# Will this change to a Trainium2 kernel pass its check?

The kernel runs 3 model parts in a row (pe, gru, lumina) on the 8 cores of one Trainium2 chip. It is written with Tile and Bass and kept as a source tree under src/, which a build step joins into one file. The check builds it, runs it in the instruction-level simulator with the race detector on, and compares the outputs with a reference. The source before the change passes.

## The change

~~~diff
--- a/src/lumina/attention.py
+++ b/src/lumina/attention.py
@@ -1,46 +1,20 @@
 from concourse import mybir
 from src.common import attend
-from src.lumina import config as c
 AF = mybir.ActivationFunctionType
 def heads(t):
     r = t["lrope"]
-    return ((r[0:64, 0, :], r[0:64, 1, :], 0, 0), (r[64:128, 0, :], r[64:128, 1, :], 64, 0), (r[0:64, 2, :], t["lk2"][:, :], 0, 1))
-def score(nc, a, t, s, u, hs):
-    s.ro.wait(nc.tensor, 1 if hs[0] == 0 else 3)
-    s.vs.wait(nc.tensor, 2 if u else 0)
-    for h in hs:
-        q, keys, _, _ = heads(t)[h]
-        last = nc.tensor.matmul(a.bank(3 * u + h, 256), lhsT=q[:, 128 * u : 128 * u + 128], rhs=keys, start=True, stop=True)
-    s.s.up(last)
-def maxima(nc, a, t, s, u, hs, n):
-    s.s.wait(nc.vector, n + 1)
-    for h in hs:
-        with nc.allow_low_precision("a maximum rounded to bfloat16 is subtracted from every key alike"):
-            s.nm.up(nc.vector.tensor_reduce(out=t["lnmx"][:, u, h : h + 1], in_=a.bank(3 * u + h, 256), axis=attend.AX.X, op=attend.ALU.max, negate=True))
-def turn_maxima(nc, a, t, k, s):
-    s.nm.wait(nc.tensor, 6)
-    s.ro.wait(nc.tensor, 3)
+    return (r[0:64, 0, :], r[0:64, 1, :]), (r[64:128, 0, :], r[64:128, 1, :]), (r[0:64, 2, :], t["lk2"][:, :])
+def scores(nc, a, t, s, h):
+    s.ro.wait(nc.tensor, 1 if h < 2 else 3)
+    q, keys = heads(t)[h]
     for u in range(2):
-        for h, (_, _, p, slot) in enumerate(heads(t)):
-            last = nc.tensor.transpose(a.bank_bf(6, 128, rows=slice(p, p + 1), at=256 * slot + 128 * u), t["lnmx"][:, u, h : h + 1], k.ident)
-    s.nt.up(last)
-def store_maxima(nc, a, t, s):
-    s.nt.wait(nc.vector, 1)
-    nc.vector.tensor_copy(t["lnmT"][0:1, :, :].rearrange("p n q -> p (n q)"), a.bank_bf(6, 512, rows=slice(0, 1)))
-    s.mt.up(nc.vector.tensor_copy(t["lnmT"][64:65, 0, :], a.bank_bf(6, 256, rows=slice(64, 65))))
-def scores(nc, a, t, s, h):
-    q, keys, p, slot = heads(t)[h]
-    for u in range(2):
-        nc.tensor.matmul(a.bank(h, 256, at=256 * u), lhsT=keys[:, 128 * u : 128 * u + 128], rhs=q, start=u == 0, stop=False, skip_group_check=True)
-    s.mt.wait(nc.tensor, 1)
-    neg = t["lnmT"][p : p + 1, slot, :].unsqueeze(1).broadcast_to([1, 2, 256])
-    last = nc.tensor.matmul(a.bank(h).rearrange("p (u q) -> p u q", u=2), lhsT=t["ones"][p : p + 1, :], rhs=neg, start=False, stop=True, skip_group_check=True)
+        last = nc.tensor.matmul(a.bank(h, 256, at=256 * u), lhsT=keys[:, 128 * u : 128 * u + 128], rhs=q, start=True, stop=True)
     if h:
         s.st2.up(last)
 def exponentials(nc, a, t, s, i):
     s.st2.wait(nc.scalar, i + 1)
     src, hs = (a.bank(0, 1024), slice(0, 2)) if i == 0 else (a.bank(2), slice(2, 3))
-    s.ex.up(nc.scalar.activation(t["lP"][:, hs, :, :].rearrange("p h u q -> p (h u q)"), src, AF.Exp, scale=c.SCALE))
+    s.ex.up(nc.scalar.activation(t["lP"][:, hs, :, :].rearrange("p h u q -> p (h u q)"), src, AF.Exp, bias=t["lsb"][:, 1:2], scale=t["lsb"][:, 0:1]))
 def weigh(nc, a, t, s, h):
     s.ex.wait(nc.tensor, 1 if h < 2 else 2)
     s.vs.wait(nc.tensor, 2)
--- /dev/null
+++ b/src/lumina/attention_true_max.py
@@ -0,0 +1,34 @@
+from concourse import mybir
+from src.common import attend
+from src.lumina import config as c
+from src.lumina.attention import OUT, heads
+AF = mybir.ActivationFunctionType
+def load_flag(nc, t):
+    return nc.values_load(t["lflag"][0:1, 0:1], min_val=0, max_val=1)
+def again(tc, a, t, k, flag):
+    with tc.If(flag != 0, preferred_fallthrough_block=False):
+        for h in range(3):
+            head(tc.nc, a, t, k, h)
+def head(nc, a, t, k, h):
+    q, keys = heads(t)[h]
+    for u in range(2):
+        ps = a.bank(0, 256)
+        nc.tensor.matmul(ps, lhsT=q[:, 128 * u : 128 * u + 128], rhs=keys, start=True, stop=True)
+        with nc.allow_low_precision("a maximum rounded to bfloat16 is subtracted from every key alike"):
+            nc.vector.tensor_reduce(out=t["lnmx"][:, 0:1], in_=ps, axis=attend.AX.X, op=attend.ALU.max, negate=True)
+        row = a.bank_bf(1, 128, rows=slice(0, 1))
+        nc.tensor.transpose(row, t["lnmx"][:, 0:1], k.ident)
+        nc.vector.tensor_copy(t["lnmT"][0:1, 128 * u : 128 * u + 128], row)
+    for u in range(2):
+        ps = a.bank(2, 256)
+        nc.tensor.matmul(ps, lhsT=keys[:, 128 * u : 128 * u + 128], rhs=q, start=True, stop=False)
+        nc.tensor.matmul(ps, lhsT=t["ones"][0:1, :], rhs=t["lnmT"][0:1, :], start=False, stop=True)
+        nc.scalar.activation(t["lP"][:, h, u, :], ps, AF.Exp, scale=c.SCALE)
+    bank, at, out, sums, slot = OUT[h]
+    for u in range(2):
+        v = (0, 64, 192)[h]
+        nc.tensor.matmul(a.bank(bank, 256, at=at), lhsT=t["lV"][:, u, v : v + 128], rhs=t["lP"][:, h, u, :], start=u == 0, stop=u == 1)
+    rc = t["lrc"][out, slot, :]
+    nc.vector.reciprocal(rc, a.bank(bank, 256, rows=sums, at=at))
+    attend.weigh(nc, t["lsend"][out, slot, :, :].rearrange("p r i -> p (r i)"), a.bank(bank, 256, rows=out, at=at), rc)
+
--- /dev/null
+++ b/src/lumina/bound.py
@@ -0,0 +1,27 @@
+from concourse import mybir
+from src.lumina import config as c
+ALU = mybir.AluOpType
+AX = mybir.AxisListType
+PER_SQUARE = c.SCALE * c.HEAD / 2 * (1 + 1 / 64)
+LIMIT = 21.5 / PER_SQUARE
+def squares(nc, t, s, stream, tk):
+    v = nc.vector
+    for ticket in tk["lg"]:
+        stream.need(v, ticket)
+    g = t["lgp"]
+    s.lq.wait(v, s.lq.up(v.tensor_tensor(out=g[:, :], in0=g[:, :], in1=g[:, :], op=ALU.mult)))
+    with nc.allow_low_precision("a bound, with a margin of 1/64"):
+        s.lq.wait(v, s.lq.up(v.tensor_reduce(out=t["lgs"][:, 0:2], in_=g[:, :].rearrange("p (h d) -> p h d", h=2), axis=AX.X, op=ALU.max)))
+        s.ls.up(v.tensor_tensor(out=t["lgs"][:, 2:3], in0=t["lgs"][:, 0:1], in1=t["lgs"][:, 1:2], op=ALU.add))
+def spread(nc, a, t, s):
+    s.ls.wait(nc.tensor, 1)
+    s.lp.up(nc.tensor.matmul(a.bank(3, 1, at=120), lhsT=t["ones"][0:1, :], rhs=t["lgs"][:, 2:3], start=True, stop=True))
+def store(nc, a, t, s):
+    v, sb = nc.vector, t["lsb"]
+    s.lp.wait(v, 1)
+    s.lb.wait(v, s.lb.up(v.tensor_copy(sb[:, 2:3], a.bank(3, 1, at=120))))
+    s.lb.wait(v, s.lb.up(v.tensor_scalar(sb[:, 3:4], sb[:, 2:3], LIMIT, None, ALU.is_le)))
+    s.lb.up(v.tensor_scalar(sb[:, 0:1], sb[:, 3:4], c.SCALE, None, ALU.mult))
+    s.lb.up(v.scalar_tensor_tensor(sb[:, 1:2], sb[:, 2:3], -PER_SQUARE, sb[:, 3:4], ALU.mult, ALU.mult))
+    s.lf2.up(v.tensor_scalar(t["lflag"][:, :], sb[0:1, 2:3], LIMIT, None, ALU.is_gt))
+
--- a/src/lumina/load.py
+++ b/src/lumina/load.py
@@ -14,6 +14,7 @@
         k["lqkv"].append(stream.load(sp, t["lwraw"][:, :, 192 * m : 192 * m + 192], ins[name].rearrange("(c p) n -> p c n", p=128)))
     k["lg"] = [stream.load(sp, t["lgrow"][row : row + 1, 64 * j : 64 * j + 64], ins[f"lumina_g_{x}n"][:].partition_broadcast(1))
                for row, halves in enumerate(("qq", "kk", "qk")) for j, x in enumerate(halves)]
+    k["lg"] += [stream.load(sp, t["lgp"][:, 64 * j : 64 * j + 64], ins[f"lumina_g_{x}n"][:].partition_broadcast(1)) for j, x in enumerate("qk")]
     k["lcs"] = [x for j, name in enumerate(("lumina_cos", "lumina_sin")) for x in rope.load(stream, sp, ins[name], t["lcs"], j, ((0, 2),))]
     return k
 def mlp_down(nc, t, ins, stream):
--- a/src/lumina/plan.py
+++ b/src/lumina/plan.py
@@ -1,4 +1,4 @@
-from src.common.arena import BF, F32
+from src.common.arena import BF, F32, I32
 EARLY = {
     "w_mod": ("A", 0, (128, 12, 1152), BF),
     "modv": ("D", 14336, (65, 384), F32),
@@ -20,6 +20,10 @@
     "lraw": ("D", 4000, (128, 12), F32),
     "lmv": ("D", 4064, (128, 4), F32),
     "lbv": ("D", 64512, (1, 192), BF),
+    "lgp": ("D", 64256, (1, 128), BF),
+    "lgs": ("D", 3008, (1, 4), BF),
+    "lsb": ("D", 2944, (128, 4), F32),
+    "lflag": ("D", 2976, (1, 1), I32),
     "lwqkv": ("D", 31744, (128, 6, 576), BF),
 }
 PLAN = {
@@ -48,8 +52,8 @@
     "lV": ("B", 16256, (128, 2, 320), BF),
     "lP": ("B", 17536, (128, 3, 2, 256), BF),
     "lln": ("B", 59392, (128, 768), F32),
-    "lnmx": ("B", 20640, (128, 2, 4), BF),
-    "lnmT": ("B", 20672, (128, 2, 256), BF),
+    "lnmx": ("B", 20640, (128, 4), BF),
+    "lnmT": ("B", 20672, (128, 256), BF),
     "lrc": ("B", 21696, (128, 3, 256), F32),
     "lsend": ("B", 24768, (128, 2, 8, 32), BF),
     "lrecv": ("B", 25792, (128, 2, 8, 32), BF),
--- a/src/lumina/sections.py
+++ b/src/lumina/sections.py
@@ -3,7 +3,7 @@
 from src.lumina import attention, ln, mlp, proj, qkv
 def attend(tc, a, t, k, stream, tk):
     nc = tc.nc
-    s = Sems(tc, "la", own="sd fin", pe="pj pv ms s nt st2 po", act="q0 lr rs ex ln rc", dve="h2 on vs sq qg tt ro nm mt")
+    s = Sems(tc, "la", own="sd fin", pe="pj pv ms st2 po", act="q0 lr rs ex ln rc", dve="h2 on vs sq qg tt ro")
     done = {}
     a.used.clear()
     with tc.tile_critical(name="lumina_attention", done=done):
@@ -13,9 +13,6 @@
             qkv.values(nc, a, t, s, u)
         qkv.means_and_turns(nc, a, t, k, s, (0, 1))
         qkv.means_and_turns(nc, a, t, k, s, (2,))
-        for u, hs in ((0, (0, 1)), (1, (0, 1)), (0, (2,)), (1, (2,))):
-            attention.score(nc, a, t, s, u, hs)
-        attention.turn_maxima(nc, a, t, k, s)
         for h in range(3):
             attention.scores(nc, a, t, s, h)
         for h in range(3):
@@ -39,9 +36,6 @@
             qkv.store_values(nc, a, t, s, u)
         qkv.turn(nc, a, t, s, (0, 1))
         qkv.turn(nc, a, t, s, (2,))
-        for n, (u, hs) in enumerate(((0, (0, 1)), (1, (0, 1)), (0, (2,)), (1, (2,)))):
-            attention.maxima(nc, a, t, s, u, hs, n)
-        attention.store_maxima(nc, a, t, s)
         attention.divide(nc, a, t, s)
         close(nc, a, s, done, "dve act pe", [(s.sd, ["lsend"])])
 def project(tc, a, t, k, stream, tk):
--- a/src/pe/mlp_section.py
+++ b/src/pe/mlp_section.py
@@ -1,12 +1,12 @@
 from src.common.sems import Sems, close
 from src.gru import drive
 from src.gru import load as gru_load
-from src.lumina import fold, mod, tables
+from src.lumina import bound, fold, mod, tables
 from src.lumina import load as l_load
 from src.pe import mlp
 def section(tc, a, t, k, ins, stream, tk, every):
     nc = tc.nc
-    s = Sems(tc, "pm", own="ge y fin", pe="mt gt bt lt up dn", act="ld", dve="mc bs lf lw lc fy se")
+    s = Sems(tc, "pm", own="ge y fin", pe="mt gt bt lt lp up dn", act="ld", dve="mc bs lf lw lc fy se lq ls lb lf2")
     done = {}
     a.used.clear()
     with tc.tile_critical(name="pe_mlp", done=done):
@@ -24,10 +24,11 @@
             if m == 20:
                 tables.transpose(nc, a, t, k, s)
                 fold.head_vectors(nc, a, t, k, s, stream, tk)
+                bound.spread(nc, a, t, s)
                 mod.columns(nc, a, t, k, s, stream, row)
             if m == 24:
                 fold.biases(nc, a, t, s, stream, tk)
-        for sem in (s.lc, s.mc, s.bs):
+        for sem in (s.lc, s.mc, s.bs, s.lf2):
             sem.wait(nc.tensor, 1)
         for n in range(2):
             mlp.down_g(nc, a, t, s, stream, tk, n)
@@ -35,9 +36,11 @@
             mlp.gelu(nc, a, t, s, m)
             if m == 14:
                 tables.duplicate(nc, t, s, stream, tk)
+        bound.squares(nc, t, s, stream, tk)
         tables.store(nc, a, t, s)
         mod.store_columns(nc, a, t, s)
         fold.store(nc, a, t, s)
+        bound.store(nc, a, t, s)
         fold.projections(nc, t, s, stream, tk)
         drive.selectors(nc, t, k, s)
         for n in range(2):
--- a/src/schedule.py
+++ b/src/schedule.py
@@ -6,6 +6,7 @@
 from src.gru import out as gru_out
 from src.gru import section as gru_section
 from src.gru.plan import PLAN as GRU_PLAN
+from src.lumina import attention_true_max as l_true_max
 from src.lumina import mod, sections
 from src.lumina import out as l_out
 from src.lumina.plan import EARLY as LUMINA_EARLY
@@ -42,8 +43,11 @@
                     body=lambda: gru_section.section(tc, a, t, k, ins, stream, tk, every))
     tc.no_sync_barrier()
     to_first(tc, pe_out.sends_e(t, y0[1]) + gru_out.sends(t, y1), [y0[1][:, :], y1[:, :]], "y1")
-    sections.attend(tc, a, t, k, stream, tk)
-    exchange.scatter(tc, [(t["lrecv"][:, :, :, :], t["lsend"][:, :, :, :])], "R p n S i -> S p n R i")
+    flag = l_true_max.load_flag(nc, t)
+    def before_heads():
+        sections.attend(tc, a, t, k, stream, tk)
+        l_true_max.again(tc, a, t, k, flag)
+    exchange.scatter(tc, [(t["lrecv"][:, :, :, :], t["lsend"][:, :, :, :])], "R p n S i -> S p n R i", before_heads)
     sections.project(tc, a, t, k, stream, tk)
     arrived = exchange.gather(tc, t["lh2_all"][:, :, :, :], t["lh2_own"][:, :, :], "R p q i -> S p R q i")
     for store in (*pe_out.store(nc, y0, outs[0], pid == 0), nc.sync.dma_start(out=outs[1][:, :], in_=y1[:, :], cond=pid == 0)):
~~~

## Review

The change replaces the per-row maximum in Lumina attention by a bound, adds four early tiles in region D, new semaphores and a conditional exact path. src/schedule.py sets the order of sections. In what order are the sections, scatter and PE attention placed there, and when are early tiles of region D placed?

~~~text
$ cat -n src/schedule.py | sed -n '1,55p'
1	from src.common import exchange, order
2	from src.common.arena import BF, Arena
3	from src.common.consts import Consts
4	from src.common.first import to_first
5	from src.common.stream import Stream
6	from src.gru import out as gru_out
7	from src.gru import section as gru_section
8	from src.gru.plan import PLAN as GRU_PLAN
9	from src.lumina import mod, sections
10	from src.lumina import out as l_out
11	from src.lumina.plan import EARLY as LUMINA_EARLY
12	from src.lumina.plan import PLAN as LUMINA_PLAN
13	from src.pe import attention_true_max, back, front, load, mlp_section
14	from src.pe import out as pe_out
15	from src.pe.plan import PLAN as PE_PLAN
16	def run(tc, ins, outs):
17	    nc = tc.nc
18	    pid = nc.sync.partition_id()
19	    a = Arena(nc)
20	    k = Consts(tc, a)
21	    t = a.place(PE_PLAN)
22	    a.place(LUMINA_EARLY)
23	    a.place(GRU_PLAN)
24	    a.place(LUMINA_PLAN)
25	    nc.vector.memset(t["ones"][:, :], 1.0)
26	    nc.vector.memset(t["V"][:, :, 64:128], 1.0)
27	    k.early(nc)
28	    stream = Stream(tc)
29	    def before_mix():
30	        tk = front.section(tc, a, t, k, ins, stream)
31	        tc.no_sync_barrier()
32	        load.own_rows(nc, t, ins, nc.gpsimd.partition_id())
33	        attention_true_max.again(tc, a, t, k)
34	        return tk
35	    tk = exchange.scatter(tc, [(t["recv_g"][:, :, :], t["send_g"][:, :, :]), (t["recv_e"][:, :, :], t["send_e"][:, :, :])], body=before_mix)
36	    back.section(tc, a, t, k, ins, stream, tk)
37	    every = mod.gather(tc, t)
38	    mlp_section.section(tc, a, t, k, ins, stream, tk, every)
39	    y0, y1 = pe_out.buffers(nc), gru_out.buffer(nc)
40	    to_first(tc, pe_out.sends_g(t, y0[0]), [y0[0][:, :]], "y0")
41	    exchange.gather(tc, t["hn_all"][:, :, :, :], t["hn_own"][:, :, :], "R p q i -> S p R q i", hold=True,
42	                    body=lambda: gru_section.section(tc, a, t, k, ins, stream, tk, every))
43	    tc.no_sync_barrier()
44	    to_first(tc, pe_out.sends_e(t, y0[1]) + gru_out.sends(t, y1), [y0[1][:, :], y1[:, :]], "y1")
45	    sections.attend(tc, a, t, k, stream, tk)
46	    exchange.scatter(tc, [(t["lrecv"][:, :, :, :], t["lsend"][:, :, :, :])], "R p n S i -> S p n R i")
47	    sections.project(tc, a, t, k, stream, tk)
48	    arrived = exchange.gather(tc, t["lh2_all"][:, :, :, :], t["lh2_own"][:, :, :], "R p q i -> S p R q i")
49	    for store in (*pe_out.store(nc, y0, outs[0], pid == 0), nc.sync.dma_start(out=outs[1][:, :], in_=y1[:, :], cond=pid == 0)):
50	        order.behind(tc, store, arrived, "output stores run beside lumina's MLP, not beside its exchanges")
51	    sections.feed_forward(tc, a, t, k, stream, tk)
52	    exchange.scatter(tc, [(t["lpr"][:, u, :], t[f"lps{u}"][:, :]) for u in range(2)], "R (S i) f -> S (R i) f")
53	    sections.finish(tc, a, t, k)
54	    l_out.send(tc, t)
55	    l_out.store(nc, t, outs[2])
~~~

src/lumina/plan.py holds the offsets that the change edits. Which Lumina tiles lie in region D, and which intervals do they take around bytes 2944 to 3016 and 64256 to 64512?

~~~text
$ cat -n src/lumina/plan.py | sed -n '1,68p'
1	from src.common.arena import BF, F32
2	EARLY = {
3	    "w_mod": ("A", 0, (128, 12, 1152), BF),
4	    "modv": ("D", 14336, (65, 384), F32),
5	    "bmod": ("D", 64512, (65, 384), BF),
6	    "lvrow": ("D", 18688, (12, 128), BF),
7	    "condb": ("D", 18944, (128, 12), BF),
8	    "lwraw": ("C", 0, (128, 12, 576), BF),
9	    "lgrow": ("C", 13824, (3, 128), BF),
10	    "lcs": ("C", 14080, (128, 2, 2, 32), BF),
11	    "lcsdup": ("C", 14336, (128, 2, 2, 128), BF),
12	    "modrow": ("C", 15360, (72, 128), F32),
13	    "cosL": ("C", 15872, (128, 256), BF),
14	    "sinL": ("D", 18944, (128, 256), BF),
15	    "modT": ("D", 15104, (128, 72), F32),
16	    "scaleT": ("D", 15392, (128, 72), F32),
17	    "modb": ("D", 15680, (128, 72), BF),
18	    "lbias": ("D", 3904, (128, 16), F32),
19	    "lgv": ("D", 3968, (128, 4), F32),
20	    "lraw": ("D", 4000, (128, 12), F32),
21	    "lmv": ("D", 4064, (128, 4), F32),
22	    "lbv": ("D", 64512, (1, 192), BF),
23	    "lwqkv": ("D", 31744, (128, 6, 576), BF),
24	}
25	PLAN = {
26	    "lw_oa": ("A", 0, (128, 8, 1536), BF),
27	    "lw_ob": ("A", 24576, (128, 4, 1536), BF),
28	    "lw_gate": ("A", 36864, (128, 12, 512), BF),
29	    "lw_up": ("A", 49152, (128, 12, 512), BF),
30	    "lw_down": ("C", 0, (128, 4, 1536), BF),
31	    "mod2": ("D", 4096, (128, 384), F32),
32	    "mod3": ("D", 5632, (128, 384), F32),
33	    "mod4": ("D", 7168, (128, 384), F32),
34	    "mod5": ("D", 8704, (128, 384), F32),
35	    "lt32": ("D", 10240, (128, 384), F32),
36	    "lxm": ("D", 11776, (128, 384), F32),
37	    "lh1": ("D", 13312, (128, 384), BF),
38	    "hn_own": ("B", 0, (128, 6, 32), BF),
39	    "hn_all": ("C", 12288, (128, 8, 6, 32), BF),
40	    "hn2": ("B", 3456, (128, 6, 256), BF),
41	    "lqg": ("B", 6528, (128, 3, 256), BF),
42	    "lsq": ("B", 8064, (128, 3, 256), BF),
43	    "lq0": ("B", 9600, (128, 3, 256), BF),
44	    "lrs": ("B", 11136, (128, 3, 256), BF),
45	    "ltmp": ("B", 12672, (128, 3, 256), BF),
46	    "lrope": ("B", 14208, (128, 3, 256), BF),
47	    "lk2": ("B", 15744, (64, 256), BF),
48	    "lV": ("B", 16256, (128, 2, 320), BF),
49	    "lP": ("B", 17536, (128, 3, 2, 256), BF),
50	    "lln": ("B", 59392, (128, 768), F32),
51	    "lnmx": ("B", 20640, (128, 2, 4), BF),
52	    "lnmT": ("B", 20672, (128, 2, 256), BF),
53	    "lrc": ("B", 21696, (128, 3, 256), F32),
54	    "lsend": ("B", 24768, (128, 2, 8, 32), BF),
55	    "lrecv": ("B", 25792, (128, 2, 8, 32), BF),
56	    "lrb": ("B", 26816, (128, 4, 32), BF),
57	    "lmodh": ("B", 27648, (128, 384), F32),
58	    "lh2": ("B", 29184, (128, 384), BF),
59	    "lh2_own": ("B", 29952, (128, 12, 32), BF),
60	    "lh2_all": ("B", 30720, (128, 8, 12, 32), BF),
61	    "lsg": ("B", 36864, (128, 4, 256), F32),
62	    "lhid": ("B", 40960, (128, 4, 256), BF),
63	    "lps0": ("B", 43008, (128, 1536), BF),
64	    "lps1": ("B", 46080, (128, 1536), BF),
65	    "lpr": ("B", 49152, (128, 2, 1536), BF),
66	    "lout": ("B", 55296, (128, 2, 1536), BF),
67	    "ly": ("B", 64512, (128, 384), BF),
68	}
~~~

The lumina plan shows that bmod and lbv start at D 64512, where lgp would end (64256 plus 128 times 2 bytes), and lbias starts at D 3904. Which PE tiles cover D 2944 to 3016 and D 64256 to 64512?

~~~text
$ cat -n src/pe/plan.py | sed -n '1,65p'
1	from src.common.arena import BF, F32, I32
2	PLAN = {
3	    "x": ("A", 0, (128, 10, 1024), BF),
4	    "hT": ("A", 20480, (128, 8, 1280), BF),
5	    "wraw": ("A", 40960, (128, 3, 8, 128), BF),
6	    "wqkv": ("A", 47104, (128, 3, 8, 128), BF),
7	    "hrow0": ("A", 53248, (128, 1024), BF),
8	    "hrow1": ("A", 55296, (128, 1024), BF),
9	    "hrow2": ("D", 30720, (128, 1024), BF),
10	    "qk0": ("A", 57344, (128, 2, 1280), BF),
11	    "csrow": ("A", 62464, (128, 2, 10, 32), BF),
12	    "w_down": ("A", 0, (128, 32, 1024), BF),
13	    "w_up0": ("B", 0, (128, 8, 2048), BF),
14	    "w_up1": ("B", 32768, (128, 8, 2048), BF),
15	    "w_o": ("C", 0, (128, 8, 1024), BF),
16	    "csdup": ("D", 19456, (128, 2, 10, 128), BF),
17	    "vec": ("D", 3136, (128, 48), F32),
18	    "gain": ("D", 3328, (128, 8), F32),
19	    "bqk": ("D", 3872, (128, 2), BF),
20	    "gb_a": ("D", 3424, (128, 2, 8), BF),
21	    "mv": ("D", 3456, (128, 16, 2), F32),
22	    "rs": ("D", 3584, (128, 16), F32),
23	    "beff": ("D", 3648, (128, 4), F32),
24	    "raw": ("D", 3680, (128, 2, 12), F32),
25	    "ksm": ("D", 3776, (128, 8), F32),
26	    "fm": ("D", 3808, (128, 8), F32),
27	    "flag": ("D", 3840, (1, 1), I32),
28	    "fmx": ("D", 2912, (128, 2, 3), F32),
29	    "cosT": ("D", 4096, (128, 1280), BF),
30	    "sinT": ("D", 6656, (128, 1280), BF),
31	    "QA": ("D", 9216, (128, 1280), BF),
32	    "QB": ("D", 11776, (128, 1280), BF),
33	    "KA": ("D", 28160, (128, 1280), BF),
34	    "KB": ("D", 61440, (128, 1280), BF),
35	    "V": ("D", 14336, (128, 10, 192), BF),
36	    "bvrow": ("D", 18176, (1, 128), BF),
37	    "bvraw": ("D", 18432, (1, 128), BF),
38	    "sq0": ("D", 25600, (128, 512), BF),
39	    "sq1": ("D", 26624, (128, 512), BF),
40	    "rope_tmp": ("D", 32768, (128, 2, 512), BF),
41	    "PT": ("D", 19456, (128, 3, 1024), BF),
42	    "nmx": ("D", 27648, (128, 10, 2), BF),
43	    "rc": ("D", 30720, (128, 2, 256), F32),
44	    "cl": ("D", 32768, (128, 2, 256), F32),
45	    "send_g": ("D", 34816, (128, 8, 96), BF),
46	    "send_e": ("D", 36352, (128, 8, 64), BF),
47	    "recv_g": ("D", 37376, (128, 8, 96), BF),
48	    "recv_e": ("D", 38912, (128, 8, 64), BF),
49	    "xo_g": ("D", 39936, (96, 1024), BF),
50	    "xo_e": ("D", 41984, (128, 512), BF),
51	    "bc_g": ("D", 43008, (128, 4, 1024), BF),
52	    "bc_e": ("D", 51200, (128, 4, 512), BF),
53	    "xb_g": ("D", 55296, (96, 1024), F32),
54	    "xb_e": ("D", 59392, (128, 512), F32),
55	    "h2T": ("D", 61440, (128, 8, 160), BF),
56	    "ones": ("D", 64000, (128, 128), BF),
57	    "vrow": ("D", 64256, (48, 128), BF),
58	    "hid": ("D", 4096, (128, 32, 160), BF),
59	    "bb_g": ("D", 19456, (96, 1024), F32),
60	    "bb_e": ("D", 23552, (128, 512), F32),
61	    "h2_g": ("D", 25600, (96, 1024), BF),
62	    "h2_e": ("D", 27648, (128, 512), BF),
63	    "y_g": ("D", 28672, (96, 1024), BF),
64	    "y_e": ("D", 30720, (128, 512), BF),
65	}
~~~

The change puts new semaphores into src/pe/mlp_section.py. In what order do the engines run there, and what precedes bound.squares, bound.spread and bound.store on each engine?

~~~text
$ cat -n src/pe/mlp_section.py | sed -n '1,45p'
1	from src.common.sems import Sems, close
2	from src.gru import drive
3	from src.gru import load as gru_load
4	from src.lumina import fold, mod, tables
5	from src.lumina import load as l_load
6	from src.pe import mlp
7	def section(tc, a, t, k, ins, stream, tk, every):
8	    nc = tc.nc
9	    s = Sems(tc, "pm", own="ge y fin", pe="mt gt bt lt up dn", act="ld", dve="mc bs lf lw lc fy se")
10	    done = {}
11	    a.used.clear()
12	    with tc.tile_critical(name="pe_mlp", done=done):
13	        tk |= gru_load.small(nc, t, ins, stream)
14	        row = stream.load(nc.sync, t["modrow"][:, :], every.rearrange("r o (c p) -> (r o c) p", p=128))
15	        s.up.wait(nc.sync, mlp.M // 2)
16	        tk |= gru_load.w_in(nc, t, ins, stream)
17	        s.up.wait(nc.sync, mlp.M)
18	        tk |= gru_load.weights(nc, t, ins, stream)
19	        s.lw.wait(nc.sync, 1)
20	        s.bt.wait(nc.sync, 1)
21	        tk |= l_load.mlp_down(nc, t, ins, stream)
22	        for m in range(mlp.M):
23	            mlp.up(nc, a, t, s, stream, tk, m)
24	            if m == 20:
25	                tables.transpose(nc, a, t, k, s)
26	                fold.head_vectors(nc, a, t, k, s, stream, tk)
27	                mod.columns(nc, a, t, k, s, stream, row)
28	            if m == 24:
29	                fold.biases(nc, a, t, s, stream, tk)
30	        for sem in (s.lc, s.mc, s.bs):
31	            sem.wait(nc.tensor, 1)
32	        for n in range(2):
33	            mlp.down_g(nc, a, t, s, stream, tk, n)
34	        for m in range(mlp.M):
35	            mlp.gelu(nc, a, t, s, m)
36	            if m == 14:
37	                tables.duplicate(nc, t, s, stream, tk)
38	        tables.store(nc, a, t, s)
39	        mod.store_columns(nc, a, t, s)
40	        fold.store(nc, a, t, s)
41	        fold.projections(nc, t, s, stream, tk)
42	        drive.selectors(nc, t, k, s)
43	        for n in range(2):
44	            mlp.finish(nc, a, t, s, "g", n)
45	        close(nc, a, s, done, "dve act pe", [(s.ge, ["hid", 0, 2]), (s.y, ["y_g"])], [every])
~~~

lgp shares D 64256 to 64512 with vrow of the PE plan, while 2944 to 3016 lies free between fmx and vec. Open hazards: vrow reuse, PE at m 20 waiting for squares behind every gelu, bank 3 column 120, flag order. On which engines do up, gelu and down_g in src/pe/mlp.py run and wait?

~~~text
$ cat -n src/pe/mlp.py | sed -n '1,42p'
1	from concourse import mybir
2	from src.pe import config as c
3	from src.pe.proj import OWN, bc
4	AF = mybir.ActivationFunctionType
5	ALU = mybir.AluOpType
6	M = c.HIDDEN // 128
7	UP_BANKS = (0, 1, 4, 5)
8	LATE = 16
9	ORDER = tuple(range(LATE, M)) + tuple(range(LATE))
10	def up(nc, a, t, s, stream, tk, m):
11	    pe = nc.tensor
12	    half, at = m // 16, 128 * (m % 16)
13	    if m % 16 == 0:
14	        for ticket in tk["w_up", half]:
15	            stream.need(pe, ticket)
16	    s.ge.wait(pe, m - 3)
17	    ps = a.bank(UP_BANKS[m % 4], 160)
18	    for ch in range(c.K):
19	        last = pe.matmul(ps, lhsT=t[f"w_up{half}"][:, ch, at : at + 128], rhs=t["h2T"][:, ch, :], start=ch == 0, stop=ch == c.K - 1)
20	    s.up.up(last)
21	def gelu(nc, a, t, s, m):
22	    s.up.wait(nc.scalar, m + 1)
23	    s.ge.up(nc.scalar.activation(t["hid"][:, m, :], a.bank(UP_BANKS[m % 4], 160), AF.Gelu_apprx_tanh, bias=t["vec"][:, 16 + m : 17 + m]))
24	def down_g(nc, a, t, s, stream, tk, n):
25	    for i, m in enumerate(ORDER):
26	        s.ge.wait(nc.tensor, m + 1)
27	        stream.need(nc.tensor, tk["w_down"][m // 4])
28	        last = nc.tensor.matmul(a.bank(2 + n, rows=slice(0, 96)), lhsT=t["hid"][:, m, 0:96], rhs=t["w_down"][:, m, 512 * n : 512 * n + 512], start=i == 0, stop=i == M - 1)
29	    s.dn.up(last)
30	def down_e(nc, a, t, i):
31	    m = ORDER[i]
32	    for n in range(2):
33	        last = nc.tensor.matmul(a.bank(6, rows=slice(64 * n, 64 * n + 64)), lhsT=t["hid"][:, m, 96:160], rhs=t["w_down"][:, m, 512 * n : 512 * n + 512], start=i == 0, stop=i == M - 1)
34	    return last
35	def finish(nc, a, t, s, own, n=0):
36	    rows, cols = slice(0, OWN[own]), slice(512 * n, 512 * n + 512)
37	    if own == "g":
38	        s.dn.wait(nc.vector, n + 1)
39	    tmp = t["bb_" + own][:, cols]
40	    s.fy.up(nc.vector.tensor_tensor(out=tmp, in0=a.bank(2 + n if own == "g" else 6, rows=rows), in1=bc(t, own, 2)[:, cols], op=ALU.mult))
41	    s.fy.wait(nc.vector, s.fy.count())
42	    s.y.up(nc.vector.tensor_tensor(out=t["y_" + own][:, cols], in0=t["xb_" + own][:, cols], in1=tmp, op=ALU.add))
~~~

The section file calls fold.head_vectors at m 20, immediately before the new bound.spread. Which banks and columns do head_vectors, biases, store and projections use, and on which engines and tickets do they wait?

~~~text
$ cat -n src/lumina/fold.py | sed -n '1,36p'
1	from concourse import mybir
2	from src.lumina import config as c
3	ALU = mybir.AluOpType
4	BIASES = ((0, 0, 128, 0), (1, 192, 128, 0), (2, 128, 64, 0), (2, 320, 64, 64))
5	def head_vectors(nc, a, t, k, s, stream, tk):
6	    for ticket in tk["lg"]:
7	        stream.need(nc.tensor, ticket)
8	    s.gt.up(nc.tensor.transpose(a.bank_bf(3, 4, at=160)[:, 0:3], t["lgrow"][:, :], k.ident[0:3, 0:3]))
9	def biases(nc, a, t, s, stream, tk):
10	    s.mc.wait(nc.tensor, 1)
11	    for ticket in tk["lqkv"]:
12	        stream.need(nc.tensor, ticket)
13	    for col, at, m, p in BIASES:
14	        for ch in range(c.K):
15	            last = nc.tensor.matmul(a.bank(3, 1, rows=slice(p, p + m), at=100 + col), lhsT=t["lwraw"][:, ch, at : at + m], rhs=t["modb"][:, ch : ch + 1], start=ch == 0, stop=ch == c.K - 1, skip_group_check=True)
16	    for ch in range(c.K):
17	        last = nc.tensor.matmul(a.bank(3, 192, rows=slice(0, 1), at=256), lhsT=t["modb"][:, ch : ch + 1], rhs=t["lwraw"][:, ch, 384:576], start=ch == 0, stop=ch == c.K - 1, skip_group_check=True)
18	    s.bt.up(last)
19	def store(nc, a, t, s):
20	    s.bt.wait(nc.vector, 1)
21	    s.gt.wait(nc.vector, 1)
22	    nc.vector.tensor_copy(t["lgv"][:, 0:3], a.bank_bf(3, 4, at=160)[:, 0:3])
23	    nc.vector.tensor_copy(t["lbias"][:, 0:3], a.bank(3, 3, at=100))
24	    s.bs.up(nc.vector.tensor_copy(t["lbv"][:, :], a.bank(3, 192, rows=slice(0, 1), at=256)))
25	def projections(nc, t, s, stream, tk):
26	    v = nc.vector
27	    for ticket in tk["lqkv"]:
28	        stream.need(v, ticket)
29	    s.mc.wait(v, 1)
30	    for q in range(c.K1):
31	        s.lf.up(v.tensor_scalar(t["lwqkv"][:, q, :], t["lwraw"][:, q, :], t["scaleT"][:, 12 + q : 13 + q], None, ALU.mult))
32	    for q in range(c.K1):
33	        s.lf.wait(v, q + 1)
34	        out = t["lwqkv"][:, q, :]
35	        last = v.scalar_tensor_tensor(out, t["lwraw"][:, 6 + q, :], t["scaleT"][:, 18 + q : 19 + q], out, ALU.mult, ALU.add)
36	    s.lw.up(last)
~~~

The section file calls mod.columns right after the point where the change puts bound.spread, and store_columns before bound.store. Which banks and columns do these use, and on which waits?

~~~text
$ cat -n src/lumina/mod.py | sed -n '1,44p'
1	from concourse import mybir
2	from src.common import exchange
3	from src.common.arena import F32
4	from src.lumina import config as c
5	AF = mybir.ActivationFunctionType
6	ALU = mybir.AluOpType
7	def turn_cond(nc, a, t, k, s, stream, tk):
8	    stream.need(nc.tensor, tk["cond"])
9	    s.ct.up(nc.tensor.transpose(a.bank_bf(6, 12), t["lvrow"][:, :], k.ident[0:12, 0:12]))
10	def product(nc, a, t, s, stream, tk, chunks):
11	    s.cs.wait(nc.tensor, 1)
12	    for ch in chunks:
13	        stream.need(nc.tensor, tk["w_mod"][ch // 4])
14	        for n in range(3):
15	            last = nc.tensor.matmul(a.bank(7, c.W, rows=slice(32 * n, 32 * n + 1)), lhsT=t["condb"][:, ch : ch + 1], rhs=t["w_mod"][:, ch, c.W * n : c.W * n + c.W], start=ch == 0, stop=False)
16	    if ch == c.K - 1:
17	        s.md.up(last)
18	def silu(nc, a, t, s):
19	    s.ct.wait(nc.scalar, 1)
20	    s.cs.up(nc.scalar.activation(t["condb"][:, :], a.bank_bf(6, 12), AF.Silu))
21	def bias(nc, a, t, s, stream, tk):
22	    for n in range(3):
23	        row = slice(32 * n, 32 * n + 1)
24	        stream.need(nc.tensor, tk["b_mod"][n])
25	        last = nc.tensor.matmul(a.bank(7, c.W, rows=row), lhsT=t["ones"][row, 0:1], rhs=t["bmod"][row, :], start=False, stop=True)
26	    s.mb.up(last)
27	def store(nc, a, t, s):
28	    s.mb.wait(nc.scalar, 1)
29	    for n in range(3):
30	        row = slice(32 * n, 32 * n + 1)
31	        s.mv.up(nc.scalar.copy(t["modv"][row, :], a.bank(7, c.W, rows=row)))
32	def gather(tc, t):
33	    every = tc.nc.dram_tensor("mod_all", [8, 3, c.W], F32)
34	    exchange.gather(tc, every[:, :, :], t["modv"][0:65:32, :], "R p f -> S R p f")
35	    return every[:, :, :]
36	def columns(nc, a, t, k, s, stream, ticket):
37	    stream.need(nc.tensor, ticket)
38	    s.mt.up(nc.tensor.transpose(a.bank(3, 72), t["modrow"][:, :], k.ident32[0:72, 0:72]))
39	def store_columns(nc, a, t, s):
40	    s.mt.wait(nc.vector, 1)
41	    ps = a.bank(3, 72)
42	    nc.vector.tensor_copy(t["modT"][:, :], ps)
43	    nc.vector.tensor_copy(t["modb"][:, :], ps)
44	    s.mc.up(nc.vector.tensor_scalar(t["scaleT"][:, :], ps, 1.0, None, ALU.add))
~~~

The change appends two loads of lgp to the ticket list lg in src/lumina/load.py. At what point and on which queue are those loads issued?

~~~text
$ cat -n src/lumina/load.py | sed -n '1,40p'
1	from src.common import rope
2	from src.lumina import config as c
3	def modulation(nc, t, ins, stream):
4	    sp = nc.sync
5	    k = {"cond": stream.load(sp, t["lvrow"][:, :], ins["lumina_cond"][0, :].rearrange("(c p) -> c p", p=128))}
6	    k["b_mod"] = [stream.load(sp, t["bmod"][32 * n : 32 * n + 1, :], ins["lumina_b_mod"][c.W * n : c.W * n + c.W].partition_broadcast(1)) for n in range(3)]
7	    w = ins["lumina_w_mod"].rearrange("(c p) n -> p c n", p=128)
8	    k["w_mod"] = [stream.load(sp, t["w_mod"][:, 4 * m : 4 * m + 4, :], w[:, 4 * m : 4 * m + 4, :]) for m in range(3)]
9	    return k
10	def projections(nc, t, ins, stream):
11	    sp = nc.sync
12	    k = {"lqkv": []}
13	    for m, name in enumerate(("lumina_w_q", "lumina_w_k", "lumina_w_v")):
14	        k["lqkv"].append(stream.load(sp, t["lwraw"][:, :, 192 * m : 192 * m + 192], ins[name].rearrange("(c p) n -> p c n", p=128)))
15	    k["lg"] = [stream.load(sp, t["lgrow"][row : row + 1, 64 * j : 64 * j + 64], ins[f"lumina_g_{x}n"][:].partition_broadcast(1))
16	               for row, halves in enumerate(("qq", "kk", "qk")) for j, x in enumerate(halves)]
17	    k["lcs"] = [x for j, name in enumerate(("lumina_cos", "lumina_sin")) for x in rope.load(stream, sp, ins[name], t["lcs"], j, ((0, 2),))]
18	    return k
19	def mlp_down(nc, t, ins, stream):
20	    return {"lw_down": [stream.load(nc.sync, t["lw_down"][:, :, :], ins["lumina_w_down"].rearrange("(c p) n -> p c n", p=128))]}
21	def gate_up(nc, t, ins, stream):
22	    k = {"lw_gu": []}
23	    for m in range(2):
24	        for name, src in (("lw_gate", "lumina_w_gate"), ("lw_up", "lumina_w_up")):
25	            w = ins[src].rearrange("(c p) n -> p c n", p=128)
26	            k["lw_gu"].append(stream.load(nc.sync, t[name][:, 6 * m : 6 * m + 6, :], w[:, 6 * m : 6 * m + 6, :]))
27	    return k
28	def w_o(nc, t, ins, stream):
29	    w = ins["lumina_w_o"].rearrange("(s d) n -> d s n", d=192)
30	    k = {"lw_o": [stream.load(nc.sync, t["lw_oa"][:, 4 * m : 4 * m + 4, :], w[0:128, 4 * m : 4 * m + 4, :]) for m in range(2)]}
31	    for odd in range(2):
32	        k["lw_o"].append(stream.load(nc.sync, t["lw_ob"][64 * odd : 64 * odd + 64, :, :], w[128:192, odd::2, :]))
33	    return k
34	def rows(nc, t, every, stream):
35	    k, flat = [], every.rearrange("r o f -> (r o f)")
36	    for j in range(2, 6):
37	        for g in range(4):
38	            at = c.D * j + c.W * g
39	            k.append(stream.load(nc.sync, t[f"mod{j}"][32 * g : 32 * g + 32, :], flat[at : at + c.W].partition_broadcast(32)))
40	    return {"mod_rows": k}
~~~

The PE plan places vrow at D 64256, the bytes that lgp would take. Where in src/ is vrow written and read, and where are the Lumina early loads with lgrow, lvrow and bmod called and consumed?

~~~text
$ grep -rnE 'vrow|l_load|lumina import load|"lgrow"|"bmod"|\["lg"\]|"lbv"|lwraw' src
src/pe/front.py:3:from src.lumina import load as l_load
src/pe/front.py:97:        tk.update(l_load.modulation(nc, t, ins, stream))
src/pe/plan.py:36:    "bvrow": ("D", 18176, (1, 128), BF),
src/pe/plan.py:57:    "vrow": ("D", 64256, (48, 128), BF),
src/pe/ln_m.py:11:    s.vt.up(nc.tensor.transpose(a.bank_bf(3, 48, at=64), t["vrow"][:, :], k.ident[0:48, 0:48]))
src/pe/ln_a.py:28:    s.be.up(nc.scalar.copy(t["bvrow"][:, :], a.bank(1, 128, rows=slice(0, 1), at=64)))
src/pe/mlp_section.py:5:from src.lumina import load as l_load
src/pe/mlp_section.py:21:        tk |= l_load.mlp_down(nc, t, ins, stream)
src/pe/back.py:2:from src.lumina import load as l_load
src/pe/back.py:46:        tk |= l_load.projections(nc, t, ins, stream)
src/pe/load.py:32:    k["vec"] = [stream.load(nc.sync, t["vrow"][row : row + n, :], ins[name].rearrange("(c p) -> c p", p=128)) for name, row, n in VECS]
src/pe/qkv.py:121:        last = nc.tensor.matmul(ps, lhsT=t["ones"][0:1, :], rhs=t["bvrow"][:, :], start=False, stop=True)
src/gru/section.py:6:from src.lumina import load as l_load
src/gru/section.py:43:        tk |= l_load.gate_up(nc, t, ins, stream)
src/gru/section.py:45:        tk |= l_load.w_o(nc, t, ins, stream)
src/gru/section.py:46:        tk |= l_load.rows(nc, t, every, stream)
src/lumina/plan.py:5:    "bmod": ("D", 64512, (65, 384), BF),
src/lumina/plan.py:6:    "lvrow": ("D", 18688, (12, 128), BF),
src/lumina/plan.py:8:    "lwraw": ("C", 0, (128, 12, 576), BF),
src/lumina/plan.py:9:    "lgrow": ("C", 13824, (3, 128), BF),
src/lumina/plan.py:22:    "lbv": ("D", 64512, (1, 192), BF),
src/lumina/mod.py:9:    s.ct.up(nc.tensor.transpose(a.bank_bf(6, 12), t["lvrow"][:, :], k.ident[0:12, 0:12]))
src/lumina/mod.py:25:        last = nc.tensor.matmul(a.bank(7, c.W, rows=row), lhsT=t["ones"][row, 0:1], rhs=t["bmod"][row, :], start=False, stop=True)
src/lumina/fold.py:6:    for ticket in tk["lg"]:
src/lumina/fold.py:8:    s.gt.up(nc.tensor.transpose(a.bank_bf(3, 4, at=160)[:, 0:3], t["lgrow"][:, :], k.ident[0:3, 0:3]))
src/lumina/fold.py:15:            last = nc.tensor.matmul(a.bank(3, 1, rows=slice(p, p + m), at=100 + col), lhsT=t["lwraw"][:, ch, at : at + m], rhs=t["modb"][:, ch : ch + 1], start=ch == 0, stop=ch == c.K - 1, skip_group_check=True)
src/lumina/fold.py:17:        last = nc.tensor.matmul(a.bank(3, 192, rows=slice(0, 1), at=256), lhsT=t["modb"][:, ch : ch + 1], rhs=t["lwraw"][:, ch, 384:576], start=ch == 0, stop=ch == c.K - 1, skip_group_check=True)
src/lumina/fold.py:24:    s.bs.up(nc.vector.tensor_copy(t["lbv"][:, :], a.bank(3, 192, rows=slice(0, 1), at=256)))
src/lumina/fold.py:31:        s.lf.up(v.tensor_scalar(t["lwqkv"][:, q, :], t["lwraw"][:, q, :], t["scaleT"][:, 12 + q : 13 + q], None, ALU.mult))
src/lumina/fold.py:35:        last = v.scalar_tensor_tensor(out, t["lwraw"][:, 6 + q, :], t["scaleT"][:, 18 + q : 19 + q], out, ALU.mult, ALU.add)
src/lumina/load.py:5:    k = {"cond": stream.load(sp, t["lvrow"][:, :], ins["lumina_cond"][0, :].rearrange("(c p) -> c p", p=128))}
src/lumina/load.py:6:    k["b_mod"] = [stream.load(sp, t["bmod"][32 * n : 32 * n + 1, :], ins["lumina_b_mod"][c.W * n : c.W * n + c.W].partition_broadcast(1)) for n in range(3)]
src/lumina/load.py:14:        k["lqkv"].append(stream.load(sp, t["lwraw"][:, :, 192 * m : 192 * m + 192], ins[name].rearrange("(c p) n -> p c n", p=128)))
src/lumina/load.py:15:    k["lg"] = [stream.load(sp, t["lgrow"][row : row + 1, 64 * j : 64 * j + 64], ins[f"lumina_g_{x}n"][:].partition_broadcast(1))
src/lumina/qkv.py:19:    s.pv.up(nc.tensor.matmul(ps, lhsT=t["ones"][0:1, :], rhs=t["lbv"][:, :], start=False, stop=True))
~~~

mlp.gelu runs on scalar and nothing read puts squares behind it; bank 3 columns 0-71, 80-81, 100-102, 120 and 256-447 are disjoint; vrow is loaded in src/pe/load.py and turned in src/pe/ln_m.py. The new scores write 512 columns of banks 0 and 1 after ro 1, earlier only 256. Which banks and waits does src/lumina/qkv.py use?

~~~text
$ cat -n src/lumina/qkv.py | sed -n '1,68p'
1	from concourse import mybir
2	from src.lumina import config as c
3	AF = mybir.ActivationFunctionType
4	ALU = mybir.AluOpType
5	TILES = (((0, 128, 0),), ((192, 128, 0),), ((128, 64, 0), (320, 64, 64)))
6	def spread(nc, t, s):
7	    s.h2.up(nc.vector.tensor_copy(t["hn2"][:, :, :].rearrange("p q (s i) -> p s q i", s=8), t["hn_all"][:, :, :, :]))
8	def project(nc, a, t, s, j):
9	    for at, m, p in TILES[j]:
10	        out = a.bank(j, 256, rows=slice(p, p + m)).rearrange("p (s i) -> p s i", s=8)
11	        for q in range(c.K1):
12	            last = nc.tensor.matmul(out, lhsT=t["lwqkv"][:, q, at : at + m], rhs=t["hn_all"][:, :, q, :], start=q == 0, stop=q == c.K1 - 1)
13	    s.pj.up(last)
14	def values(nc, a, t, s, u):
15	    s.h2.wait(nc.tensor, 1)
16	    ps = a.bank(3 + u, 192)
17	    for q in range(c.K1):
18	        nc.tensor.matmul(ps, lhsT=t["hn2"][:, q, 128 * u : 128 * u + 128], rhs=t["lwqkv"][:, q, 384:576], start=q == 0, stop=False)
19	    s.pv.up(nc.tensor.matmul(ps, lhsT=t["ones"][0:1, :], rhs=t["lbv"][:, :], start=False, stop=True))
20	def store_values(nc, a, t, s, u):
21	    s.pv.wait(nc.vector, u + 1)
22	    s.on.wait(nc.vector, 1)
23	    out = t["lV"][:, u, :].rearrange("p (x d) -> p x d", x=5)[:, 0::2, :]
24	    s.vs.up(nc.vector.tensor_copy(out, a.bank(3 + u, 192).rearrange("p (h d) -> p h d", h=3)))
25	def add_bias(nc, a, t, s, j):
26	    s.pj.wait(nc.scalar, j + 1)
27	    s.q0.up(nc.scalar.activation(t["lq0"][:, j, :], a.bank(j, 256), AF.Identity, bias=t["lbias"][:, j : j + 1]))
28	def scale_square(nc, t, s, j):
29	    s.q0.wait(nc.vector, j + 1)
30	    q = t["lq0"][:, j, :]
31	    s.sq.up(nc.vector.tensor_tensor(out=t["lsq"][:, j, :], in0=q, in1=q, op=ALU.mult))
32	    s.qg.up(nc.vector.tensor_scalar(t["lqg"][:, j, :], q, t["lgv"][:, j : j + 1], None, ALU.mult))
33	def means_and_turns(nc, a, t, k, s, js):
34	    n = len(js)
35	    s.sq.wait(nc.tensor, js[-1] + 1)
36	    s.qg.wait(nc.tensor, js[-1] + 1)
37	    cols = lambda x: t[x][:, js[0] : js[-1] + 1, :].rearrange("p j q -> p (j q)")
38	    nc.tensor.matmul(a.bank(5 if n == 2 else 6, 256 * n), lhsT=k.head_mean, rhs=cols("lsq"), start=True, stop=True, skip_group_check=True)
39	    rot = a.bank(7, 512) if n == 2 else a.bank(6, 256, at=256)
40	    s.ms.up(nc.tensor.matmul(rot, lhsT=k.rot, rhs=cols("lqg"), start=True, stop=True, skip_group_check=True))
41	def root(nc, a, t, k, s, js):
42	    n, i = len(js), 1 if len(js) == 2 else 2
43	    s.ms.wait(nc.scalar, i)
44	    out = t["lrs"][:, js[0] : js[-1] + 1, :].rearrange("p j q -> p (j q)")
45	    tmp = t["lln"][:, 256 * js[0] : 256 * (js[-1] + 1)]
46	    s.lr.up(nc.scalar.activation(tmp, a.bank(5 if n == 2 else 6, 256 * n), AF.Ln, bias=k.eps6[:, 0:1]))
47	    s.lr.wait(nc.scalar, s.lr.count())
48	    s.rs.up(nc.scalar.activation(out, tmp, AF.Exp, scale=-0.5))
49	def turn(nc, a, t, s, js):
50	    v, n, i = nc.vector, len(js), 1 if len(js) == 2 else 2
51	    js = slice(js[0], js[-1] + 1)
52	    rot = (a.bank(7, 512) if n == 2 else a.bank(6, 256, at=256)).rearrange("p (j q) -> p j q", j=n)
53	    sin, cos = (t[x][:, :].unsqueeze(1).broadcast_to([128, n, 256]) for x in ("sinL", "cosL"))
54	    s.ms.wait(v, i)
55	    if n == 1:
56	        s.lr.wait(v, 2)
57	    s.tt.up(v.tensor_tensor(out=t["ltmp"][:, js, :], in0=rot, in1=sin, op=ALU.mult))
58	    out = t["lrope"][:, js, :]
59	    s.tt.up(v.tensor_tensor(out=out, in0=t["lqg"][:, js, :], in1=cos, op=ALU.mult))
60	    s.tt.wait(v, s.tt.count())
61	    s.tt.up(v.tensor_tensor(out=out, in0=out, in1=t["ltmp"][:, js, :], op=ALU.add))
62	    s.rs.wait(v, i)
63	    s.tt.wait(v, s.tt.count())
64	    if n == 2:
65	        s.ro.up(v.tensor_tensor(out=out, in0=out, in1=t["lrs"][:, js, :], op=ALU.mult))
66	    else:
67	        for dst, p in ((t["lrope"][0:64, 2, :], slice(0, 64)), (t["lk2"][:, :], slice(64, 128))):
68	            s.ro.up(v.tensor_tensor(out=dst, in0=t["lrope"][p, 2, :], in1=t["lrs"][p, 2, :], op=ALU.mult))
~~~

In src/lumina/qkv.py project takes 256 columns of banks 0 to 2 and the turns use banks 5 to 7. src/pe/back.py calls l_load.projections at line 46. What does the sync queue wait on before that call, and does that order the new lgp loads behind the reads of vrow at the same bytes?

~~~text
$ cat -n src/pe/back.py | sed -n '1,51p'
1	from src.common.sems import Sems, close
2	from src.lumina import load as l_load
3	from src.lumina import mod
4	from src.pe import ln_m, load, proj
5	def section(tc, a, t, k, ins, stream, tk):
6	    nc = tc.nc
7	    s = Sems(tc, "pb", own="h2 mv fin", pe="vt ct md mb pj fm tr", act="vec cs", dve="pp px bb xa st ag fi fo hr", pool="gm ve rs xm")
8	    done = {}
9	    a.used.clear()
10	    with tc.tile_critical(name="pe_back", done=done):
11	        ln_m.vectors(nc, a, t, k, s, stream, tk)
12	        proj.project(nc, a, t, s, "g")
13	        proj.project(nc, a, t, s, "e")
14	        mod.turn_cond(nc, a, t, k, s, stream, tk)
15	        mod.product(nc, a, t, s, stream, tk, range(6))
16	        ln_m.transpose(nc, a, t, k, s, "g")
17	        ln_m.fold_mix(nc, a, t, k, s)
18	        mod.product(nc, a, t, s, stream, tk, range(6, 12))
19	        mod.bias(nc, a, t, s, stream, tk)
20	        ln_m.transpose(nc, a, t, k, s, "e")
21	        ln_m.store_vectors(nc, a, t, s)
22	        mod.silu(nc, a, t, s)
23	        for own in "ge":
24	            ln_m.store(nc, a, t, s, nc.scalar, own)
25	        mod.store(nc, a, t, s)
26	        proj.prepare(nc, t, s, stream, tk)
27	        for n in range(2):
28	            proj.add(nc, a, t, s, "g", n)
29	            ln_m.stats(nc, t, s, "g", n)
30	        ln_m.aggregate(nc, t, s, "g")
31	        proj.add(nc, a, t, s, "e")
32	        ln_m.stats(nc, t, s, "e")
33	        ln_m.aggregate(nc, t, s, "e")
34	        ln_m.normalize(nc, t, s, "g")
35	        ln_m.fold_out(nc, a, t, s)
36	        ln_m.store(nc, a, t, s, nc.vector, "g")
37	        ln_m.normalize(nc, t, s, "e")
38	        ln_m.store(nc, a, t, s, nc.vector, "e")
39	        ln_m.prepare(nc, t, s)
40	        for own in "ge":
41	            ln_m.rstd(nc, t, k, s, own)
42	        s.pj.wait(nc.gpsimd, 3)
43	        s.gm.up(nc.gpsimd.memset(t["gh0"][:, :], 0.0))
44	        ln_m.residual(nc, t, s)
45	        s.pj.wait(nc.sync, 3)
46	        tk |= l_load.projections(nc, t, ins, stream)
47	        s.md.wait(nc.sync, 1)
48	        tk["w_down"] = load.down(nc, t, ins, stream, 0) + tk["w_down"]
49	        s.gm.wait(nc.sync, 1)
50	        s.bb.wait(nc.sync, 2)
51	        close(nc, a, s, done, "dve act pe pool", [(s.mv, ["modv", 3]), (s.h2, ["h2T", 0, 2])])
~~~

src/pe/back.py line 45 holds sync at pj 3 behind the turn of vrow, if project increments pj on PE. Where does src/ have pj increments on PE, and where does it already load a flag with values_load?

~~~text
$ grep -rnE '^[A-Z0-9, ]+ = |scale=t\[|is_gt|is_le|no_sync_barrier|s\.pj\.up|"flag"|values_load|log_sums|Sems\(tc|def (warm|inverse|weigh)|a\.bank\(6\)|bank\(5' src
src/main.py:2:MESH = ("core_a", "core_b", "hbm")
src/pe/proj.py:3:ALU = mybir.AluOpType
src/pe/proj.py:4:OWN = {"g": 96, "e": 128}
src/pe/proj.py:27:            s.pj.up(last)
src/pe/proj.py:32:        s.pj.up(last)
src/pe/config.py:1:ROWS, D, HEADS, HEAD, HIDDEN = 1280, 1024, 16, 64, 4096
src/pe/config.py:2:TILES = ROWS // 128
src/pe/config.py:3:K = D // 128
src/pe/config.py:4:EPS = 1e-5
src/pe/config.py:5:SCALE = 0.125
src/pe/config.py:6:FIRST = 512
src/pe/config.py:7:G, E = 96, 64
src/pe/config.py:8:STEPS, SEQ = 6, 16
src/pe/config.py:9:GROUPS = ((0, 256), (256, 512), (768, 512))
src/pe/mlp.py:4:AF = mybir.ActivationFunctionType
src/pe/mlp.py:5:ALU = mybir.AluOpType
src/pe/mlp.py:6:M = c.HIDDEN // 128
src/pe/mlp.py:8:LATE = 16
src/pe/mlp.py:9:ORDER = tuple(range(LATE, M)) + tuple(range(LATE))
src/pe/front.py:6:PE = """H12 T0 H3 T1 H2 B K0 T2 Q0 V0 T3 V1 x0 y0 c0 c1 c2 T4 c3 c4 c5 T5 K1 Q1 T6 k0 q0 T7 k1 V2 x1 T8 q1 y1 V3 T9
src/pe/front.py:8:ACT = "T0 W T1 B K0 T2 Q0 D0 V0 T3 V1 D1 c0 c1 c2 T4 y0 c3 c4 c5 T5 K1 Q1 T6 T7 V2 T8 y1 V3 T9 K2"
src/pe/front.py:9:DVE = """S0 G0 S1 N0 G1 A W S2 N1 G2 S3 N2 G3 S4 N3 G4 F0 x0 y0 S5 N4 G5 X0 S6 N5 G6 S7 N6 G7 S8 N7 G8 S9 N8 G9 F1 x1 y1
src/pe/front.py:11:LATE = (("V4", "V4", ""), ("Q2", "Q2", "y2"), ("y2 q2", "y2", "q2"))
src/pe/front.py:12:UNIT = {"K": lambda g: 2 * g, "Q": lambda g: 2 * g + 1}
src/pe/front.py:13:NORM = {"x": "K", "y": "Q"}
src/pe/front.py:19:    s = Sems(tc, "pf", own="ws fin", pe="bm tr ct pj rt nr pv st2 po fl", act="be ht cd cs qb nq vv ex",
src/pe/attention_true_max.py:5:AF = mybir.ActivationFunctionType
src/pe/attention_true_max.py:6:CHUNKS = ((0, 512), (512, 512), (1024, 256))
src/pe/attention_true_max.py:8:    with tc.If(tc.nc.values_load(t["flag"][0:1, 0:1], min_val=0, max_val=1) != 0, preferred_fallthrough_block=False):
src/pe/plan.py:2:PLAN = {
src/pe/plan.py:27:    "flag": ("D", 3840, (1, 1), I32),
src/pe/ln_m.py:5:AF = mybir.ActivationFunctionType
src/pe/ln_m.py:6:ALU = mybir.AluOpType
src/pe/ln_m.py:7:SLOT = {"g": 10, "e": 11}
src/pe/ln_a.py:4:AF = mybir.ActivationFunctionType
src/pe/ln_a.py:5:ALU = mybir.AluOpType
src/pe/attention.py:4:AF = mybir.ActivationFunctionType
src/pe/attention.py:5:ALU = mybir.AluOpType
src/pe/attention.py:6:AX = mybir.AxisListType
src/pe/attention.py:7:BLOCKS = (512, 768, 1024, 0, 256)
(132 lines in all)
~~~

src/pe/proj.py lines 27 and 32 increment pj in project. Still open: the flag register held over attend without no_sync_barrier, the total of semaphores, and the two row groups for head 1 in the exact path. Does the changed kernel pass the check?

## Verdict

1. The change drops the measured row maxima: exponentials use bias and scale from lsb, and an If repeats the heads when lflag is set.
2. Memory: lgp (D 64256, 256 bytes) ends where bmod starts and aliases vrow. PE turns vrow first in back.py (line 11); sync waits pj 3 (line 45) before the loads, so the reuse is ordered. lsb 2944-2960, lflag 2976-2980 and lgs 3008-3016 lie between fmx (ends 2936) and vec (3136).
3. Deadlock: squares comes first on DVE and needs the lg tickets; spread waits ls; store waits lp behind fold.store; PE waits lf2 before down_g. gelu is on scalar, so no cycle results.
4. Bank 3: column 120 is outside 0-71, 80-81, 100-102 and 256-447; lf2 follows the DVE read, before down_g overwrites the bank.
5. Attend: project uses 256 columns of banks 0-2, turns use 5-7. ro 1 and ro 3 follow the add_bias reads through q0; st2, ex and vs still guard the rest.
6. Range: below LIMIT exponents stay within 43, representable in bfloat16.
7. Open, weighed as likely harmless: the register held over attend without no_sync_barrier (the PE path has a section and an If in a scatter body, but loads later), the semaphore total, and in the exact path head 1 mixes rows 64-127 and row 0 in bank 2, which matters if the flag rises.

Forecast: passes.

## The check

~~~text
tile_stack_pe_gru_lumina.py: 49 modules, 2144 lines
Relative error of output 0 in the simulator: 3.132e-03
Relative error of output 1 in the simulator: 4.552e-03
Relative error of output 2 in the simulator: 4.999e-03
1 passed
~~~

## What the pass rests on

The changed kernel passed with output 2 at 4.999e-03. A candidate for the guard is the wait for lf2 before down_g, which with n equal to 1 writes rows 0 to 95 of bank 3. Does the race detector judge by waits or by the simulated times?

~~~text
$ grep -rnE 'RaceCondition|race.?detect|happens.?before|vector.?clock' lib/concourse
(library or docs, not printed)
~~~

Which lines of src/ name lf2, the lc, mc and bs list, or wait on a vector semaphore from the tensor engine?

~~~text
$ grep -rnE 'lf2|s\.(lc|mc|bs|lf|lw|fy|se|lb|lq|ls|lp)\.(wait|up)|s\.lc,' src
src/pe/mlp.py:40:    s.fy.up(nc.vector.tensor_tensor(out=tmp, in0=a.bank(2 + n if own == "g" else 6, rows=rows), in1=bc(t, own, 2)[:, cols], op=ALU.mult))
src/pe/mlp.py:41:    s.fy.wait(nc.vector, s.fy.count())
src/pe/mlp_section.py:9:    s = Sems(tc, "pm", own="ge y fin", pe="mt gt bt lt lp up dn", act="ld", dve="mc bs lf lw lc fy se lq ls lb lf2")
src/pe/mlp_section.py:19:        s.lw.wait(nc.sync, 1)
src/pe/mlp_section.py:31:        for sem in (s.lc, s.mc, s.bs, s.lf2):
src/gru/drive.py:7:    s.se.up(nc.vector.memset(t["gsel"][:, :, :], 0.0))
src/gru/drive.py:8:    s.se.wait(nc.vector, 1)
src/gru/drive.py:9:    s.se.up(nc.vector.tensor_copy(t["gsel"][:, :, 0:16], k.ident[0:96, 0:96].rearrange("p (t i) -> p t i", t=c.STEPS)))
src/lumina/tables.py:20:    s.lc.up(last)
src/lumina/bound.py:12:    s.lq.wait(v, s.lq.up(v.tensor_tensor(out=g[:, :], in0=g[:, :], in1=g[:, :], op=ALU.mult)))
src/lumina/bound.py:14:        s.lq.wait(v, s.lq.up(v.tensor_reduce(out=t["lgs"][:, 0:2], in_=g[:, :].rearrange("p (h d) -> p h d", h=2), axis=AX.X, op=ALU.max)))
src/lumina/bound.py:15:        s.ls.up(v.tensor_tensor(out=t["lgs"][:, 2:3], in0=t["lgs"][:, 0:1], in1=t["lgs"][:, 1:2], op=ALU.add))
src/lumina/bound.py:17:    s.ls.wait(nc.tensor, 1)
src/lumina/bound.py:18:    s.lp.up(nc.tensor.matmul(a.bank(3, 1, at=120), lhsT=t["ones"][0:1, :], rhs=t["lgs"][:, 2:3], start=True, stop=True))
src/lumina/bound.py:21:    s.lp.wait(v, 1)
src/lumina/bound.py:22:    s.lb.wait(v, s.lb.up(v.tensor_copy(sb[:, 2:3], a.bank(3, 1, at=120))))
src/lumina/bound.py:23:    s.lb.wait(v, s.lb.up(v.tensor_scalar(sb[:, 3:4], sb[:, 2:3], LIMIT, None, ALU.is_le)))
src/lumina/bound.py:24:    s.lb.up(v.tensor_scalar(sb[:, 0:1], sb[:, 3:4], c.SCALE, None, ALU.mult))
src/lumina/bound.py:25:    s.lb.up(v.scalar_tensor_tensor(sb[:, 1:2], sb[:, 2:3], -PER_SQUARE, sb[:, 3:4], ALU.mult, ALU.mult))
src/lumina/bound.py:26:    s.lf2.up(v.tensor_scalar(t["lflag"][:, :], sb[0:1, 2:3], LIMIT, None, ALU.is_gt))
src/lumina/mod.py:44:    s.mc.up(nc.vector.tensor_scalar(t["scaleT"][:, :], ps, 1.0, None, ALU.add))
src/lumina/fold.py:10:    s.mc.wait(nc.tensor, 1)
src/lumina/fold.py:24:    s.bs.up(nc.vector.tensor_copy(t["lbv"][:, :], a.bank(3, 192, rows=slice(0, 1), at=256)))
src/lumina/fold.py:29:    s.mc.wait(v, 1)
src/lumina/fold.py:31:        s.lf.up(v.tensor_scalar(t["lwqkv"][:, q, :], t["lwraw"][:, q, :], t["scaleT"][:, 12 + q : 13 + q], None, ALU.mult))
src/lumina/fold.py:33:        s.lf.wait(v, q + 1)
src/lumina/fold.py:36:    s.lw.up(last)
~~~

The first grep did not settle whether races are judged by waits or times; it named race_detector.pyi with RaceCondition and PsumBankConflict. The second printed lf2 waited on just in src/pe/mlp_section.py line 31, with bs raised before bound.store. Does the kernel fail without lf2 there?

The tensor engine waits for lf2 in src/pe/mlp_section.py line 31 before down_g. With n equal to 1, down_g writes all 512 columns of bank 3 on rows 0 to 95, while bound.store on the vector engine reads column 120 of that bank (src/lumina/bound.py line 22). The waits on lc, mc and bs end with increments that come before that read, as fold.store runs ahead of bound.store. Without lf2 no increment after the read is waited for by the tensor engine, so the write and the read should be unordered: a data race.

~~~diff
--- a/src/pe/mlp_section.py
+++ b/src/pe/mlp_section.py
@@ -28,7 +28,7 @@
                 mod.columns(nc, a, t, k, s, stream, row)
             if m == 24:
                 fold.biases(nc, a, t, s, stream, tk)
-        for sem in (s.lc, s.mc, s.bs, s.lf2):
+        for sem in (s.lc, s.mc, s.bs):
             sem.wait(nc.tensor, 1)
         for n in range(2):
             mlp.down_g(nc, a, t, s, stream, tk, n)
~~~

The build should succeed, and the race detector likely raises RaceCondition on the PSUM pair of banks 2 and 3, between the vector copy of column 120 in bound.store and a down_g matmul with n equal to 1.

~~~text
tile_stack_pe_gru_lumina.py: 49 modules, 2144 lines
E   concourse.bass_interp.WorkerRaceCondition: Worker process crashed during simulation: 1 (exit code 1), 2 (exit code 1), 3 (exit code 1), 4 (exit code 1), 5 (exit code 1), 6 (exit code 1), 7 (exit code 1), 8 (exit code 1)
E   Worker 1 raised bass_rust.PsumBankConflict: PSUM bank conflict (core 0): PE WRITE(banks23) and the earlier DVE READ(banks23) both use PSUM bank 3, partitions 0-31, and nothing orders them: the earlier instruction is DVE instruction #186 and engine PE is only synchronized with DVE instructions through #185. Two engines may not access one 2048-byte PSUM bank within the same 32-partition quadrant at the same time, reads included and whether or not their bytes overlap (here partitions 0-127 on DVE and 0-95 on PE): the bank is one single-ported RAM per partition and the hardware does not arbitrate. On trn2 the NEFF runs to completion and NRT reports TRAINIUM_NC_ERROR_TYPE_PSUM_COLLISION (NRT_EXEC_COMPLETED_WITH_ERR, code 1004), a colliding read can return corrupted data and a colliding Activation or DVE write is mostly dropped; measured for every pairing of a PE write, an Activation read or write and a DVE read or write in one block, clean across quadrants and across banks. Order the two with a semaphore wait, or put them on different banks. (neuron-cc's scheduler fences such pairs, i
E   Prior Instruction I-2686 : DVE TensorCopy wait:S[pe_4]>=10 out=[dt.float32@timed_kernel/lsb_192_set+2:[[4, 128], [1, 1]]] in=[dt.float32@banks23_set+632:[[1024, 128], [1, 1]]]  update:S[dve_9]++1 layer=timed_kernel
E   Current Instruction I-2558 :  PE Matmult out=[dt.float32@banks23_set+512:[[1024, 96], [1, 512]]] in=[dt.bfloat16@timed_kernel/w_down_117_set+16896:[[32768, 128], [1, 512]], dt.bfloat16@timed_kernel/hid_163_set+2560:[[5120, 128], [1, 96]]] start_tensor_calc=True stop_tensor_calc=False tile_size=(128, 128) tile_position=(0, 0)  layer=timed_kernel
E   Prior READ AP: PhysicalAccessPattern(ap=[[1024, 128], [1, 1]], offset=632, dtype=dt.float32, dynamic_ap_info=None, memref='banks23', memsetref='banks23_set', shape_register=None, bass_ap=None)
E   Current WRITE AP: PhysicalAccessPattern(ap=[[1024, 96], [1, 512]], offset=512, dtype=dt.float32, dynamic_ap_info=None, memref='banks23', memsetref='banks23_set', shape_register=None, bass_ap=None)
E   Prior Instruction Traceback:
E     File "test_sim_stack_pe_gru_lumina.py", line 1161, in test_tile_stack_pe_gru_lumina
E       _rtest()
E     File "test_sim_stack_pe_gru_lumina.py", line 867, in test_tile_stack_pe_gru_lumina
E       _ret = tile_stack_pe_gru_lumina_kernel(tc, ins, outs)
E     File "src/main.py:8, in tile_stack_pe_gru_lumina_kernel
E       schedule__run(tc, ins, outs)
E     File "src/schedule.py:39, in schedule__run
E       pe_mlp_section__section(tc, a, t, k, ins, stream, tk, every)
E     File "src/pe/mlp_section.py:43, in pe_mlp_section__section
E       lumina_bound__store(nc, a, t, s)
E     File "src/lumina/bound.py:22, in lumina_bound__store
E       s.lb.wait(v, s.lb.up(v.tensor_copy(sb[:, 2:3], a.bank(3, 1, at=120))))
E   Current Instruction Traceback:
E     File "test_sim_stack_pe_gru_lumina.py", line 1161, in test_tile_stack_pe_gru_lumina
E       _rtest()
E     File "test_sim_stack_pe_gru_lumina.py", line 867, in test_tile_stack_pe_gru_lumina
E       _ret = tile_stack_pe_gru_lumina_kernel(tc, ins, outs)
E     File "src/main.py:8, in tile_stack_pe_gru_lumina_kernel
E       schedule__run(tc, ins, outs)
E     File "src/schedule.py:39, in schedule__run
E       pe_mlp_section__section(tc, a, t, k, ins, stream, tk, every)
E     File "src/pe/mlp_section.py:34, in pe_mlp_section__section
E       pe_mlp__down_g(nc, a, t, s, stream, tk, n)
E     File "src/pe/mlp.py:28, in pe_mlp__down_g
E       last = nc.tensor.matmul(a.bank(2 + n, rows=slice(0, 96)), lhsT=t["hid"][:, m, 0:96], rhs=t["w_down"][:, m, 512 * n : 512 * n + 512], start=i == 0, stop=i == pe_mlp__M - 1)
E   (The other workers' errors are in this exception's `raised`, and on stderr.)
1 failed
~~~

## Why

In `src/lumina/bound.py`, `store` copies column 120 of PSUM bank 3 into `lsb` on the vector engine; a later vector instruction there, the write of `lflag`, raises `lf2`. In `src/pe/mlp_section.py`, the tensor engine waits for `lf2` before `down_g`, whose pass with n equal to 1 writes bank 3. With that wait the check passed; with only it removed, worker 1 raised `PsumBankConflict` between that copy and a `down_g` matmul, since the waits on `lc`, `mc` and `bs` end at earlier vector instructions. The runs do not isolate other orders, such as `ls` before `spread` or `pj` before the load of `lgp`.

To carry away: in these runs, the check passed where the tensor engine's waits before `down_g` reached the last preceding vector read of bank 3, and failed where they stopped one read short.

Read before the verdict: src/schedule.py:1-55, src/lumina/plan.py:1-68, src/pe/plan.py:1-65, src/pe/mlp_section.py:1-45, src/pe/mlp.py:1-42, src/lumina/fold.py:1-36, src/lumina/mod.py:1-44, src/lumina/load.py:1-40, src/lumina/qkv.py:1-68, src/pe/back.py:1-51.
